# Will this change to a Trainium2 kernel pass its check?

The kernel runs 3 model parts in a row (pe, gru, lumina) on the 8 cores of one Trainium2 chip. It is written with Tile and Bass and kept as a source tree under src/, which a build step joins into one file. The check builds it, runs it in the instruction-level simulator with the race detector on, and compares the outputs with a reference. The source before the change passes.

## The change

~~~diff
--- a/src/pe/front.py
+++ b/src/pe/front.py
@@ -7,19 +7,19 @@
 def names(op, *numbers):
     return " ".join(f"{op}{n}" for n in numbers)
 LAST = attention.PER * len(attention.BLOCKS)
-PE = """H6 M H6 T0 H2 T1 H1 T2 B K0 T3 T4 x0 V0 Q0 T5 c0 c1 T6 c2 c3 K1 T7 T8 c4 c5 y0 T9 x1 k0 q0 K2 k1 V1 x2 k2
-        s0 V2 s1 s2 w0 V3 s3 w1 s4 w2 V4 s5 w3 s6 w4 Q1 s7 w5 s8 w6 y1 s9 w7 q1 Q2a s10 w8 Q2b s11 w9 s12 w10 y2
-        s13 w11 q2 """ + " ".join(f"s{n + 2} w{n}" for n in range(12, LAST - 2)) + f" w{LAST - 2} w{LAST - 1}"
-ACT = "T0 T1 W T2 B K0 T3 T4 V0 Q0 T5 c0 c1 T6 c2 c3 K1 T7 T8 c4 c5 T9 K2 V1 e0 V2 e1 e2 V3 e3 V4 e4 e5 Q1 e6 e7 e8 e9 Q2 " + names("e", *range(10, LAST))
-DVE = """S0 G0 S1 N0 G1 S2 N1 G2 A W N2 S3 G3 S4 N3 G4 S5 N4 G5 x0 S6 N5 G6 X0 S7 N6 G7 S8 N7 G8 S9 N8 G9 y0 N9
-         x1 Y0 X1 k0 q0 x2 X2 Z0 k1 k2 d0 y1 Y1 Z1 q1 d1 y2 Y2 Z2 q2 d2 d3 d4"""
+PE = """H6 M H14 T0 H7 T1 H6 T2 B K0 T3 T4 x0 V0 Q0 T5 c0 c1 T6 c2 c3 K1 T7 T8 c4 c5 y0 T9 x1 k0 q0 V1 K2 k1 V2 x2 k2
+        s0 V3 s1 s2 w0 V4 s3 w1 Q1 s4 w2 s5 w3 y1 s6 w4 Q2a q1 s7 w5 Q2b s8 w6 s9 w7 y2 s10 w8 s11 w9 q2
+        """ + " ".join(f"s{n + 2} w{n}" for n in range(10, LAST - 2)) + f" w{LAST - 2} w{LAST - 1}"
+ACT = "T0 T1 W T2 B K0 T3 T4 V0 Q0 T5 c0 c1 T6 c2 c3 K1 T7 T8 c4 c5 T9 V1 K2 V2 e0 V3 e1 e2 V4 e3 Q1 e4 e5 e6 e7 Q2 " + names("e", *range(8, LAST))
+DVE = """S0 G0 N0 S1 G1 S2 N1 G2 A W N2 S3 G3 S4 N3 G4 S5 N4 G5 x0 S6 N5 G6 X0 S7 N6 G7 S8 N7 G8 S9 N8 G9 y0 N9
+         x1 Y0 X1 k0 q0 x2 X2 Z0 k1 k2 y1 Y1 Z1 q1 d0 y2 Y2 Z2 q2 d1 d2 d3 d4"""
 POOL = "R0 R1 R2 R3 R4 D0 R5 D1 R6 D2 R7 D3 R8 R9 D4 D5"
 TURNS = Turns(pe=PE, act=ACT, dve=DVE)
 UNIT = {"K": 0, "Q": 1, "k": 0, "q": 1, "x": 0, "y": 1, "X": 0, "Y": 1}
 def section(tc, a, t, k, ins, stream):
     nc, tk = tc.nc, {}
     s = Sems(tc, "pf", own="ws fg fin", pe="bm tr ct pj rt nr pv st2 po fl qt", act="be ht cs qb vv ex ln qs",
-             dve="vec st ag hr t1 qc ro sq nk kb bd cl fm rc nd", pool="ve rs wo cd")
+             dve="vec st ag hr t1 qc ro sq nk kb bd cl fm rc nd", pool="ve rs wo cd bz")
     def pe(order):
         for op, i, part in steps(order):
             m = 2 * i + UNIT.get(op, 0)
@@ -97,6 +97,7 @@
         tk.update(load.second(nc, t, s, ins, stream, tk))
         tk.update(l_load.modulation(nc, t, ins, stream))
         tk.update(load.rows(nc, t, ins, stream))
+        s.bz.up(nc.gpsimd.memset(t["bvrow"][:, :], 0.0))
         pool(POOL)
         pe(PE)
         mod.silu(nc, a, t, s)
--- a/src/pe/ln_a.py
+++ b/src/pe/ln_a.py
@@ -21,8 +21,9 @@
     s.bm.up(pe.matmul(row, lhsT=one, rhs=t["braw"][:, 2, :], start=False, stop=True))
 def store_biases(nc, a, t, s):
     s.bm.wait(nc.scalar, 1)
+    s.bz.wait(nc.scalar, 1)
     nc.scalar.copy(t["beff"][:, 0:2], a.bank(5, 2))
-    s.be.up(nc.scalar.copy(t["bvrow"][:, :], a.bank(5, 128, rows=slice(0, 1), at=64)))
+    s.be.up(nc.scalar.copy(t["bvrow"][0:1, :], a.bank(5, 128, rows=slice(0, 1), at=64)))
 def scale_weights(nc, t, s, stream, tk, eng, chunks):
     s.vec.wait(eng, 1)
     for ticket in tk["w"]:
--- a/src/pe/plan.py
+++ b/src/pe/plan.py
@@ -30,7 +30,7 @@
     "K": ("D", 11776, (128, 1280), BF),
     "csdup": ("D", 19456, (128, 2, 10, 128), BF),
     "V": ("D", 14336, (128, 10, 192), BF),
-    "bvrow": ("D", 18176, (1, 128), BF),
+    "bvrow": ("D", 18176, (128, 128), BF),
     "braw": ("D", 28672, (1, 3, 128), BF),
     "sq0": ("D", 25600, (128, 512), BF),
     "sq1": ("D", 26624, (128, 512), BF),
--- a/src/pe/qkv.py
+++ b/src/pe/qkv.py
@@ -28,12 +28,13 @@
     s.cs.wait(nc.tensor, x - 1)
     s.be.wait(nc.tensor, 1)
     for n in range(w):
-        last = rope.transpose(nc, t["csdup"], j, tile + n, w, n, k.ident, a.bank(4 + x % 2, 128 * w))
+        last = nc.tensor.transpose(a.bank_bf(4 + x % 2, 128, at=128 * n), t["csdup"][:, j, tile + n, :], k.ident)
     s.ct.up(last)
 def store_block(nc, a, t, s, x):
     j, at, w, _ = block(x)
     s.ct.wait(nc.scalar, x + 1)
-    s.cs.up(nc.scalar.copy(t[("cosT", "sinT")[j]][:, at : at + 128 * w], a.bank(4 + x % 2, 128 * w)))
+    out = t[("cosT", "sinT")[j]][:, at : at + 128 * w].rearrange("q (p n) -> q p n", n=w)
+    s.cs.up(nc.scalar.copy(out, a.bank_bf(4 + x % 2, 128 * w).rearrange("q (n p) -> q p n", n=w)))
 def project(nc, a, t, s, turns, m, part=""):
     col, at, n, _ = unit(m)
     s.ws.wait(nc.tensor, 8)
@@ -114,7 +115,7 @@
         ps = a.bank(6 + v % 2, 128, at=128 * i)
         for ch in range(c.K):
             nc.tensor.matmul(ps, lhsT=t["hT"][:, ch, 128 * (2 * v + i) : 128 * (2 * v + i) + 128], rhs=t["wqkv"][:, 2, ch, :], start=ch == 0, stop=False)
-        last = nc.tensor.matmul(ps, lhsT=t["ones"][0:1, :], rhs=t["bvrow"][:, :], start=False, stop=True)
+        last = nc.tensor.matmul(ps, lhsT=t["ones"][:, :], rhs=t["bvrow"][:, :], start=False, stop=True)
     s.pv.up(last)
 def store_values(nc, a, t, s, v):
     s.pv.wait(nc.scalar, v + 1)
~~~

## Review

The change reorders PE, ACT and DVE programs, adds semaphore bz with a memset of bvrow, widens bvrow to 128 rows and moves the table transposes to bank_bf. First is front.py: which op letters map to which functions, and in which program order are the engines called?

~~~text
$ cat -n src/pe/front.py | sed -n '1,80p'
1	from src.common.sems import Sems, close
2	from src.common.turns import Turns, steps
3	from src.common.warm import warm
4	from src.lumina import load as l_load
5	from src.lumina import mod
6	from src.pe import attention, attention_true_max, ln_a, load, proj, qkv
7	def names(op, *numbers):
8	    return " ".join(f"{op}{n}" for n in numbers)
9	LAST = attention.PER * len(attention.BLOCKS)
10	PE = """H6 M H6 T0 H2 T1 H1 T2 B K0 T3 T4 x0 V0 Q0 T5 c0 c1 T6 c2 c3 K1 T7 T8 c4 c5 y0 T9 x1 k0 q0 K2 k1 V1 x2 k2
11	        s0 V2 s1 s2 w0 V3 s3 w1 s4 w2 V4 s5 w3 s6 w4 Q1 s7 w5 s8 w6 y1 s9 w7 q1 Q2a s10 w8 Q2b s11 w9 s12 w10 y2
12	        s13 w11 q2 """ + " ".join(f"s{n + 2} w{n}" for n in range(12, LAST - 2)) + f" w{LAST - 2} w{LAST - 1}"
13	ACT = "T0 T1 W T2 B K0 T3 T4 V0 Q0 T5 c0 c1 T6 c2 c3 K1 T7 T8 c4 c5 T9 K2 V1 e0 V2 e1 e2 V3 e3 V4 e4 e5 Q1 e6 e7 e8 e9 Q2 " + names("e", *range(10, LAST))
14	DVE = """S0 G0 S1 N0 G1 S2 N1 G2 A W N2 S3 G3 S4 N3 G4 S5 N4 G5 x0 S6 N5 G6 X0 S7 N6 G7 S8 N7 G8 S9 N8 G9 y0 N9
15	         x1 Y0 X1 k0 q0 x2 X2 Z0 k1 k2 d0 y1 Y1 Z1 q1 d1 y2 Y2 Z2 q2 d2 d3 d4"""
16	POOL = "R0 R1 R2 R3 R4 D0 R5 D1 R6 D2 R7 D3 R8 R9 D4 D5"
17	TURNS = Turns(pe=PE, act=ACT, dve=DVE)
18	UNIT = {"K": 0, "Q": 1, "k": 0, "q": 1, "x": 0, "y": 1, "X": 0, "Y": 1}
19	def section(tc, a, t, k, ins, stream):
20	    nc, tk = tc.nc, {}
21	    s = Sems(tc, "pf", own="ws fg fin", pe="bm tr ct pj rt nr pv st2 po fl qt", act="be ht cs qb vv ex ln qs",
22	             dve="vec st ag hr t1 qc ro sq nk kb bd cl fm rc nd", pool="ve rs wo cd")
23	    def pe(order):
24	        for op, i, part in steps(order):
25	            m = 2 * i + UNIT.get(op, 0)
26	            if op == "M":
27	                mod.turn_cond(nc, a, t, k, s, stream, tk)
28	            elif op == "T":
29	                ln_a.transpose(nc, a, t, k, s, i)
30	            elif op == "B":
31	                ln_a.biases(nc, a, t, s, stream, tk)
32	            elif op == "H":
33	                warm(nc, a, t, i, 7)
34	            elif op in "xy":
35	                qkv.norms(nc, a, t, k, s, TURNS, m)
36	            elif op == "c":
37	                qkv.table_block(nc, a, t, k, s, i)
38	            elif op == "V":
39	                qkv.values(nc, a, t, s, TURNS, i)
40	            elif op in "KQ":
41	                qkv.project(nc, a, t, s, TURNS, m, part)
42	            elif op in "sw":
43	                (attention.scores if op == "s" else attention.weigh)(nc, a, t, s, TURNS, i)
44	            else:
45	                qkv.rotate(nc, a, t, k, s, TURNS, m)
46	    def act(order):
47	        for op, i, _ in steps(order):
48	            if op == "W":
49	                ln_a.scale_weights(nc, t, s, stream, tk, nc.scalar, range(4))
50	            elif op == "T":
51	                ln_a.evacuate(nc, a, t, s, i)
52	            elif op == "B":
53	                ln_a.store_biases(nc, a, t, s)
54	            elif op == "c":
55	                qkv.store_block(nc, a, t, s, i)
56	            elif op == "V":
57	                qkv.store_values(nc, a, t, s, i)
58	            elif op == "e":
59	                attention.exponentials(nc, a, t, s, i)
60	            else:
61	                qkv.add_bias(nc, a, t, s, TURNS, 2 * i + UNIT[op])
62	    def dve(order):
63	        for op, i, _ in steps(order):
64	            m = 2 * i + UNIT.get(op, 0)
65	            if op == "S":
66	                ln_a.stats(nc, t, s, stream, tk, i)
67	            elif op == "G":
68	                ln_a.aggregate(nc, t, s, i)
69	            elif op == "N":
70	                ln_a.normalize(nc, t, s, i)
71	            elif op == "A":
72	                ln_a.gain(nc, t, s, stream, tk)
73	            elif op == "W":
74	                ln_a.scale_weights(nc, t, s, stream, tk, nc.vector, range(4, 8))
75	            elif op in "xy":
76	                qkv.square(nc, t, s, TURNS, m)
77	            elif op in "XY":
78	                qkv.maximum(nc, a, t, s, TURNS, m)
79	            elif op == "Z":
80	                qkv.bound(nc, t, s, TURNS, i)
~~~

Next is src/pe/qkv.py: which waits and increments stand in the projection, value and norm functions that the new orders move about?

~~~text
$ cat -n src/pe/qkv.py | sed -n '1,80p'
1	from concourse import mybir
2	from src.common import rope
3	from src.pe import config as c
4	AF = mybir.ActivationFunctionType
5	ALU = mybir.AluOpType
6	AX = mybir.AxisListType
7	OPS = ("KQ", "kq", "xy", "XY")
8	BANK = (2, 3, 2, 6, 2, 7)
9	TURN_BANK = (4, 5, 4, 6, 7, 7)
10	def unit(m):
11	    name = "Q" if m % 2 else "K"
12	    return (0 if m % 2 else 1), *c.GROUPS[name][m // 2], name
13	def group(name, row):
14	    return 2 * max(g for g, (at, _) in enumerate(c.GROUPS[name]) if at <= row) + (name == "Q")
15	def count(turns, engine, ops, m):
16	    return turns(engine, ops, ops[m % 2], m // 2)
17	def duplicate(nc, t, s, stream, tk, x):
18	    stream.need(nc.gpsimd, tk["cs"][x])
19	    j, _, w, tile = block(x)
20	    for h in range(2):
21	        last = rope.duplicate(nc, t["csrow"], t["csdup"], slice(tile, tile + w), j, h)
22	    s.cd.up(last)
23	def block(x):
24	    return x // 3, *((0, 4, 0), (512, 4, 4), (1024, 2, 8))[x % 3]
25	def table_block(nc, a, t, k, s, x):
26	    j, at, w, tile = block(x)
27	    s.cd.wait(nc.tensor, x + 1)
28	    s.cs.wait(nc.tensor, x - 1)
29	    s.be.wait(nc.tensor, 1)
30	    for n in range(w):
31	        last = rope.transpose(nc, t["csdup"], j, tile + n, w, n, k.ident, a.bank(4 + x % 2, 128 * w))
32	    s.ct.up(last)
33	def store_block(nc, a, t, s, x):
34	    j, at, w, _ = block(x)
35	    s.ct.wait(nc.scalar, x + 1)
36	    s.cs.up(nc.scalar.copy(t[("cosT", "sinT")[j]][:, at : at + 128 * w], a.bank(4 + x % 2, 128 * w)))
37	def project(nc, a, t, s, turns, m, part=""):
38	    col, at, n, _ = unit(m)
39	    s.ws.wait(nc.tensor, 8)
40	    s.ht.wait(nc.tensor, (at + n) // 128)
41	    if m in (2, 4):
42	        s.nk.wait(nc.tensor, count(turns, "dve", "XY", m - 2))
43	    s.vv.wait(nc.tensor, {3: 5, 5: 4}.get(m, 0))
44	    for ch in range(4 if part == "b" else 0, 4 if part == "a" else c.K):
45	        last = nc.tensor.matmul(a.bank(BANK[m], n), lhsT=t["wqkv"][:, col, ch, :], rhs=t["hT"][:, ch, at : at + n], start=ch == 0, stop=ch == c.K - 1, skip_group_check=True)
46	    if part != "a":
47	        s.pj.up(last)
48	def add_bias(nc, a, t, s, turns, m):
49	    col, at, n, _ = unit(m)
50	    s.be.wait(nc.scalar, 1)
51	    s.pj.wait(nc.scalar, count(turns, "pe", "KQ", m))
52	    s.qb.up(nc.scalar.activation(t["qk0"][:, col, at : at + n], a.bank(BANK[m], n), AF.Identity, bias=t["beff"][:, col : col + 1]))
53	def rotate(nc, a, t, k, s, turns, m):
54	    col, at, n, _ = unit(m)
55	    s.qb.wait(nc.tensor, count(turns, "act", "KQ", m))
56	    s.cs.wait(nc.tensor, 6)
57	    if m == 2:
58	        s.t1.wait(nc.tensor, count(turns, "dve", "kq", 0))
59	    elif m == 4:
60	        s.vv.wait(nc.tensor, 2)
61	    elif m in (3, 5):
62	        s.nk.wait(nc.tensor, count(turns, "dve", "XY", m))
63	    s.rt.up(nc.tensor.matmul(a.bank(TURN_BANK[m], n), lhsT=k.rot, rhs=t["qk0"][:, col, at : at + n], start=True, stop=True, skip_group_check=True))
64	def combine(nc, a, t, s, turns, m):
65	    col, at, n, name = unit(m)
66	    cols, turn = slice(at, at + n), count(turns, "dve", "kq", m)
67	    q, tmp = t["qk0"][:, col, cols], t["rope_tmp"][:, turn % 2, 0:n]
68	    s.cs.wait(nc.vector, 6)
69	    s.ro.wait(nc.vector, turn - 2)
70	    s.rt.wait(nc.vector, count(turns, "pe", "kq", m))
71	    s.t1.up(nc.vector.tensor_tensor(out=tmp, in0=a.bank(TURN_BANK[m], n), in1=t["sinT"][:, cols], op=ALU.mult))
72	    s.qc.up(nc.vector.tensor_tensor(out=q, in0=q, in1=t["cosT"][:, cols], op=ALU.mult))
73	    s.qc.wait(nc.vector, turn)
74	    s.ro.up(nc.vector.tensor_tensor(out=t[name][:, cols], in0=q, in1=tmp, op=ALU.add))
75	MARGIN = 1 + 1 / 64
76	K_ALL, Q_UNITS, OTHER, BIAS, LARGER = 3, 4, 8, 11, 14
77	def square(nc, t, s, turns, m):
78	    col, at, n, _ = unit(m)
79	    q = t["qk0"][:, col, at : at + n]
80	    s.qb.wait(nc.vector, count(turns, "act", "KQ", m))
~~~

The lines showed rotate, project and table_block with their waits: Q1 awaits vv 5, Q2 awaits vv 4, k2 awaits vv 2. Next is the rest of qkv.py: what do norms, maximum, bound, values and store_values wait for, and do fixed counts there depend on the order changed?

~~~text
$ cat -n src/pe/qkv.py | sed -n '74,122p'
74	    s.ro.up(nc.vector.tensor_tensor(out=t[name][:, cols], in0=q, in1=tmp, op=ALU.add))
75	MARGIN = 1 + 1 / 64
76	K_ALL, Q_UNITS, OTHER, BIAS, LARGER = 3, 4, 8, 11, 14
77	def square(nc, t, s, turns, m):
78	    col, at, n, _ = unit(m)
79	    q = t["qk0"][:, col, at : at + n]
80	    s.qb.wait(nc.vector, count(turns, "act", "KQ", m))
81	    if m > 1:
82	        s.nr.wait(nc.vector, count(turns, "pe", "xy", m - 2))
83	    s.sq.up(nc.vector.tensor_tensor(out=t[f"sq{m % 2}"][:, 0:n], in0=q, in1=q, op=ALU.mult))
84	def norms(nc, a, t, k, s, turns, m):
85	    n = unit(m)[2]
86	    s.sq.wait(nc.tensor, count(turns, "dve", "xy", m))
87	    s.nr.up(nc.tensor.matmul(a.bank(BANK[m], n), lhsT=k.head_mean, rhs=t[f"sq{m % 2}"][:, 0:n], start=True, stop=True, skip_group_check=True))
88	def maximum(nc, a, t, s, turns, m):
89	    n, at = unit(m)[2], (Q_UNITS if m % 2 else 0) + m // 2
90	    s.nr.wait(nc.vector, count(turns, "pe", "xy", m))
91	    s.nk.up(nc.vector.tensor_reduce(out=t["ksm"][:, at : at + 1], in_=a.bank(BANK[m], n), axis=AX.X, op=ALU.max))
92	def bound(nc, t, s, turns, u):
93	    v, x = nc.vector, t["ksm"]
94	    s.nk.wait(v, count(turns, "dve", "XY", 2 * u + 1))
95	    step = lambda inst: s.kb.wait(v, s.kb.up(inst))
96	    first = K_ALL if u == 0 else Q_UNITS + u
97	    n = Q_UNITS + u + 1 - first
98	    if u == 0:
99	        s.nk.wait(v, max(count(turns, "dve", "XY", m) for m in (0, 2, 4)))
100	        step(v.tensor_reduce(out=x[:, K_ALL : K_ALL + 1], in_=x[:, 0:3], axis=AX.X, op=ALU.max))
101	    for h in range(2):
102	        last = v.tensor_copy(x[64 * h : 64 * h + 64, OTHER : OTHER + n], x[64 - 64 * h : 128 - 64 * h, first : first + n])
103	    step(last)
104	    step(v.tensor_tensor(out=x[:, LARGER + 2 - n : LARGER + 2], in0=x[:, first : first + n], in1=x[:, OTHER : OTHER + n], op=ALU.max))
105	    s.bd.up(v.tensor_scalar(x[:, BIAS + u : BIAS + u + 1], x[:, LARGER + 1 : LARGER + 2], x[:, LARGER : LARGER + 1], -c.SCALE * c.HEAD / 2 * MARGIN, ALU.add, ALU.mult))
106	def values(nc, a, t, s, turns, v):
107	    if v == 3:
108	        s.t1.wait(nc.tensor, count(turns, "dve", "kq", 4))
109	    s.ws.wait(nc.tensor, 8)
110	    s.ht.wait(nc.tensor, 2 * v + 2)
111	    s.be.wait(nc.tensor, 1)
112	    s.vv.wait(nc.tensor, v - 1)
113	    for i in range(2):
114	        ps = a.bank(6 + v % 2, 128, at=128 * i)
115	        for ch in range(c.K):
116	            nc.tensor.matmul(ps, lhsT=t["hT"][:, ch, 128 * (2 * v + i) : 128 * (2 * v + i) + 128], rhs=t["wqkv"][:, 2, ch, :], start=ch == 0, stop=False)
117	        last = nc.tensor.matmul(ps, lhsT=t["ones"][0:1, :], rhs=t["bvrow"][:, :], start=False, stop=True)
118	    s.pv.up(last)
119	def store_values(nc, a, t, s, v):
120	    s.pv.wait(nc.scalar, v + 1)
121	    out = t["V"][:, 2 * v : 2 * v + 2, :].rearrange("p n (x d) -> p n x d", x=3)[:, :, 0::2, :]
122	    s.vv.up(nc.scalar.copy(out, a.bank(6 + v % 2, 256).rearrange("p (n x d) -> p n x d", n=2, x=2)))
~~~

The lines showed that values before the change reads row 0 of t["ones"] with t["bvrow"], where the diff makes it read all rows of both, and that V3 awaits t1 of k2. Next is the memory plan: which tiles lie in region D at bytes 18176 to 18431, and what shape does ones have?

~~~text
$ cat -n src/pe/plan.py | sed -n '1,63p'
1	from src.common.arena import BF, F32, I32
2	PLAN = {
3	    "x": ("A", 0, (128, 10, 1024), BF),
4	    "hT": ("A", 20480, (128, 8, 1280), BF),
5	    "wraw": ("A", 40960, (128, 3, 8, 128), BF),
6	    "wqkv": ("A", 47104, (128, 3, 8, 128), BF),
7	    "hrow0": ("A", 53248, (128, 1024), BF),
8	    "hrow1": ("A", 55296, (128, 1024), BF),
9	    "hrow2": ("D", 30720, (128, 1024), BF),
10	    "qk0": ("A", 57344, (128, 2, 1280), BF),
11	    "csrow": ("A", 62464, (128, 2, 10, 32), BF),
12	    "w_down": ("A", 0, (128, 32, 1024), BF),
13	    "w_up0": ("B", 0, (128, 8, 2048), BF),
14	    "w_up1": ("B", 32768, (128, 8, 2048), BF),
15	    "w_o": ("C", 0, (128, 8, 1024), BF),
16	    "vec": ("D", 3136, (128, 48), F32),
17	    "gain": ("D", 3328, (128, 8), F32),
18	    "gb_a": ("D", 3424, (128, 2, 8), BF),
19	    "mv": ("D", 3456, (128, 16, 2), F32),
20	    "rs": ("D", 3584, (128, 16), F32),
21	    "beff": ("D", 3648, (128, 4), F32),
22	    "raw": ("D", 3680, (128, 2, 12), F32),
23	    "ksm": ("D", 3360, (128, 16), F32),
24	    "fm": ("D", 3808, (128, 8), F32),
25	    "flag": ("D", 3840, (1, 1), I32),
26	    "fmx": ("D", 2912, (128, 2, 3), F32),
27	    "cosT": ("D", 4096, (128, 1280), BF),
28	    "sinT": ("D", 6656, (128, 1280), BF),
29	    "Q": ("D", 9216, (128, 1280), BF),
30	    "K": ("D", 11776, (128, 1280), BF),
31	    "csdup": ("D", 19456, (128, 2, 10, 128), BF),
32	    "V": ("D", 14336, (128, 10, 192), BF),
33	    "bvrow": ("D", 18176, (1, 128), BF),
34	    "braw": ("D", 28672, (1, 3, 128), BF),
35	    "sq0": ("D", 25600, (128, 512), BF),
36	    "sq1": ("D", 26624, (128, 512), BF),
37	    "rope_tmp": ("D", 32768, (128, 2, 512), BF),
38	    "PT": ("D", 19456, (128, 3, 1024), BF),
39	    "nmx": ("D", 27648, (128, 10, 2), BF),
40	    "nmT": ("D", 28160, (128, 256), BF),
41	    "rc": ("D", 30720, (128, 2, 256), F32),
42	    "cl": ("D", 61440, (128, 2, 256), F32),
43	    "send": ("D", 34816, (128, 8, 160), BF),
44	    "recv": ("D", 37376, (128, 8, 160), BF),
45	    "xo_g": ("D", 39936, (96, 1024), BF),
46	    "xo_e": ("D", 41984, (128, 512), BF),
47	    "bc_g": ("D", 43008, (128, 3, 1024), BF),
48	    "b_o": ("D", 49152, (1, 1024), BF),
49	    "bc_e": ("D", 53248, (128, 2, 512), BF),
50	    "xb_g": ("D", 55296, (96, 1024), F32),
51	    "xb_e": ("D", 59392, (128, 512), F32),
52	    "h2T": ("D", 61440, (128, 8, 160), BF),
53	    "ones": ("D", 64000, (128, 128), BF),
54	    "vrow": ("D", 64256, (48, 128), BF),
55	    "hid": ("D", 4096, (128, 32, 160), BF),
56	    "lb_o": ("D", 19456, (1, 1024), BF),
57	    "bb_g": ("D", 19456, (96, 1024), F32),
58	    "bb_e": ("D", 23552, (128, 512), F32),
59	    "h2_g": ("D", 25600, (96, 1024), BF),
60	    "h2_e": ("D", 27648, (128, 512), BF),
61	    "y_g": ("D", 28672, (96, 1024), BF),
62	    "y_e": ("D", 30720, (128, 512), BF),
63	}
~~~

In the plan bvrow holds D 18176 to 18431 alone: V ends at 14336 + 10*192*2 = 18176 and csdup begins at 19456; ones is (128, 128). Next is the tail of front.py: what stands ahead of the memset on Pool, and what closes the section?

~~~text
$ cat -n src/pe/front.py | sed -n '78,113p'
78	                qkv.maximum(nc, a, t, s, TURNS, m)
79	            elif op == "Z":
80	                qkv.bound(nc, t, s, TURNS, i)
81	            elif op == "d":
82	                attention.divide(nc, a, t, k, s, i)
83	            else:
84	                qkv.combine(nc, a, t, s, TURNS, m)
85	    def pool(order):
86	        for op, i, _ in steps(order):
87	            if op == "R":
88	                ln_a.rstd(nc, t, k, s, i)
89	            else:
90	                qkv.duplicate(nc, t, s, stream, tk, i)
91	    done = {}
92	    a.used.clear()
93	    attention_true_max.expect_to_skip(tc)
94	    with tc.tile_critical(name="pe_front", done=done):
95	        tk.update(l_load.cond(nc, t, ins, stream))
96	        tk.update(load.first(nc, t, ins, stream))
97	        tk.update(load.second(nc, t, s, ins, stream, tk))
98	        tk.update(l_load.modulation(nc, t, ins, stream))
99	        tk.update(load.rows(nc, t, ins, stream))
100	        pool(POOL)
101	        pe(PE)
102	        mod.silu(nc, a, t, s)
103	        nc.scalar.preload_act_table_set("natural_log_exp_and_others")
104	        act(ACT)
105	        dve(DVE)
106	        attention.report(nc, a, t, s)
107	        s.vv.wait(nc.sync, 5)
108	        s.ro.wait(nc.sync, 6)
109	        tk["w_mod"].append(l_load.w_mod(nc, t, ins, stream, 2))
110	        tk["w_down"] = load.down(nc, t, ins, stream, 1)
111	        proj.fold_scale(nc, t, s, stream, tk, qkv.count(TURNS, "dve", "kq", 4))
112	        close(nc, a, s, done, "dve act pe pool", [(s.fg, ["flag", "send"])])
113	    return tk
~~~

The lines showed the memset would come after the loads and before the Pool order, and close joins dve, act, pe and pool at the end. Next is arena.py: does bank_bf exist, what dtype and offset does it give, and does a.used track banks?

~~~text
$ cat -n src/common/arena.py | sed -n '1,50p'
1	from concourse import mybir
2	BF = mybir.dt.bfloat16
3	F32 = mybir.dt.float32
4	I32 = mybir.dt.int32
5	SIZE = {BF: 2, F32: 4, I32: 4}
6	REGIONS = {"A": (0, 65536), "B": (65536, 65536), "C": (131072, 16384), "D": (147456, 65344)}
7	TOTAL = 212800
8	BANK = 512
9	class Tensors(dict):
10	    def __init__(self, used):
11	        super().__init__()
12	        self.used = used
13	    def __getitem__(self, name):
14	        self.used.add(name)
15	        return super().__getitem__(name)
16	class Arena:
17	    def __init__(self, nc):
18	        self.nc = nc
19	        base = -(-nc.sbuf_base // 32) * 32
20	        self.slab = nc.alloc_sbuf_tensor("arena_slab", [128, TOTAL], mybir.dt.uint8)
21	        self.base = base
22	        self.pairs = [nc.alloc_psum_tensor(f"banks{2 * i}{2 * i + 1}", [128, 2 * BANK], F32) for i in range(4)]
23	        self.used = set()
24	        self.t = Tensors(self.used)
25	    def place(self, plan):
26	        for name, (region, offset, shape, dtype) in plan.items():
27	            start, room = REGIONS[region]
28	            size = SIZE[dtype]
29	            for n in shape[1:]:
30	                size *= n
31	            assert offset % 32 == 0 and offset + size <= room, (name, offset, size, room)
32	            assert name not in self.t, name
33	            self.t[name] = self.nc.alloc_sbuf_tensor_at(name, list(shape), dtype, offset=self.base + start + offset)
34	        return self.t
35	    def bank(self, i, cols=BANK, rows=slice(0, 128), at=0):
36	        start = BANK * (i % 2) + at
37	        assert start + cols <= 2 * BANK
38	        self.used.add(i // 2)
39	        return self.pairs[i // 2][rows, start : start + cols]
40	    def bank_bf(self, i, cols=2 * BANK, rows=slice(0, 128), at=0):
41	        return self.bank(i, cols // 2, rows, at // 2).bitcast(BF)
42	    def whole(self, *names):
43	        out = []
44	        for n in names:
45	            x = self.pairs[n] if isinstance(n, int) else dict.__getitem__(self.t, n)
46	            out.append(x[tuple(slice(None) for _ in x.shape)])
47	        return out
48	    def touched(self, *but):
49	        names = [n for n in self.used if n not in but]
50	        return self.whole(*sorted(names, key=str))
~~~

bank_bf exists and casts half as many F32 columns to bfloat16, so block n of a table starts at bfloat16 column 128*n. Next is rope.py: which column of the bank did the replaced transpose give to token p of tile n, and through what dtype?

~~~text
$ cat -n src/common/rope.py | sed -n '1,13p'
1	def load(stream, queue, source, csrow, j, blocks):
2	    tickets, tile = [], 0
3	    for at, w in blocks:
4	        src = source[at : at + 128 * w, :].rearrange("(p n) d -> p n d", n=w)
5	        tickets.append(stream.load(queue, csrow[:, j, tile : tile + w, :], src))
6	        tile += w
7	    return tickets
8	def duplicate(nc, csrow, out, tiles, j, h):
9	    n = tiles.stop - tiles.start
10	    dst = out[:, j, tiles, 64 * h : 64 * h + 64].rearrange("p n (i two) -> p n i two", two=2)
11	    return nc.gpsimd.tensor_copy(dst, csrow[:, j, tiles, :].unsqueeze(3).broadcast_to([128, n, 32, 2]))
12	def transpose(nc, dup, j, tile, w, n, ident, ps):
13	    return nc.tensor.matmul(ps[:, n :: w] if w > 1 else ps, lhsT=dup[:, j, tile, :], rhs=ident, start=True, stop=True, skip_group_check=True)
~~~

The replaced transpose put token p of tile n at column p*w + n, the same column the new copy in store_block fills from block n, column p. Where else in src are tensor.transpose, bank_bf, ident, bvrow, ones and csdup used, and with which shapes?

~~~text
$ grep -rnE 'tensor\.transpose|bank_bf|ident|bvrow|"ones"|csdup' src
src/pe/proj.py:25:        pe.matmul(place(a, own, n), lhsT=k.ident[0:m, 0:m], rhs=t["xo_" + own][:, cols], start=True, stop=False, skip_group_check=True)
src/pe/proj.py:27:            pe.matmul(place(a, own, n), lhsT=t["ones"][0:1, 0:96], rhs=t["lb_o"][:, cols], start=False, stop=False, skip_group_check=True)
src/pe/proj.py:30:                pe.matmul(a.bank(2, rows=slice(64 * f, 64 * f + 64)), lhsT=t["ones"][0:1, 0:64], rhs=t["lb_o"][:, 512 * f : 512 * f + 512], start=False, stop=False, skip_group_check=True)
src/pe/attention_true_max.py:26:            ps = a.bank_bf(4 + h, 128, rows=row)
src/pe/attention_true_max.py:27:            nc.tensor.transpose(ps, t["nmx"][:, i, h : h + 1], k.ident)
src/pe/attention_true_max.py:38:                nc.tensor.matmul(a.bank(pair + h, Q, at=Q * kt), lhsT=t["ones"][row, :], rhs=t["nmT"][row, :], start=False, stop=True)
src/pe/plan.py:31:    "csdup": ("D", 19456, (128, 2, 10, 128), BF),
src/pe/plan.py:33:    "bvrow": ("D", 18176, (1, 128), BF),
src/pe/plan.py:53:    "ones": ("D", 64000, (128, 128), BF),
src/pe/ln_m.py:12:    s.vt.up(nc.tensor.transpose(a.bank_bf(3, 48, at=64), t["vrow"][:, :], k.ident[0:48, 0:48]))
src/pe/ln_m.py:15:    s.vec.up(nc.scalar.copy(t["vec"][:, :], a.bank_bf(3, 48, at=64)))
src/pe/ln_m.py:55:            ps = a.bank_bf(4 + ch // 5, 96, at=128 * (ch % 5))
src/pe/ln_m.py:56:            last = nc.tensor.transpose(ps, h[:, 128 * ch : 128 * ch + 128], k.ident[0:96, 0:96])
src/pe/ln_m.py:62:            last = nc.tensor.transpose(a.bank_bf(3 - j // 2, 128, at=128 * (j % 2)), h[:, 128 * j : 128 * j + 128], k.ident)
src/pe/ln_m.py:77:            scale(nc, t, s, eng, ch, t["h2T"][:, ch, 0:96], a.bank_bf(4 + ch // 5, 96, at=128 * (ch % 5)))
src/pe/ln_m.py:81:                scale(nc, t, s, eng, 4 * f + j, t["h2T"][:, 4 * f + j, 96:160], a.bank_bf(3 - j // 2, 64, at=128 * (j % 2) + 64 * f))
src/pe/ln_a.py:13:    b_a, one = t["gb_a"][:, 1, :], t["ones"][0:1, 0:1]
src/pe/ln_a.py:25:    s.be.up(nc.scalar.copy(t["bvrow"][:, :], a.bank(5, 128, rows=slice(0, 1), at=64)))
src/pe/ln_a.py:54:    ps, h = a.bank_bf(i % 2), t[f"hrow{i % 3}"]
src/pe/ln_a.py:56:        last = nc.tensor.transpose(ps[:, 128 * ch : 128 * ch + 128], h[:, ch :: c.K], k.ident)
src/pe/ln_a.py:60:    ps = a.bank_bf(i % 2).rearrange("p (c r) -> p c r", c=c.K)
src/pe/attention.py:87:    s.fl.up(nc.tensor.matmul(a.bank(0, 128, rows=slice(0, 1)), lhsT=t["fm"][:, 5:6], rhs=k.ident32[:, :], start=True, stop=True))
src/pe/qkv.py:21:        last = rope.duplicate(nc, t["csrow"], t["csdup"], slice(tile, tile + w), j, h)
src/pe/qkv.py:31:        last = rope.transpose(nc, t["csdup"], j, tile + n, w, n, k.ident, a.bank(4 + x % 2, 128 * w))
src/pe/qkv.py:117:        last = nc.tensor.matmul(ps, lhsT=t["ones"][0:1, :], rhs=t["bvrow"][:, :], start=False, stop=True)
src/gru/drive.py:10:    s.se.up(nc.vector.tensor_copy(t["gsel"][0:96, :, 0:16], k.ident[0:96, 0:96].rearrange("p (t i) -> p t i", t=c.STEPS)))
src/gru/drive.py:13:        last = nc.tensor.transpose(a.bank_bf(5, 96, at=96 * q), t["y_g"][:, 128 * q : 128 * q + 128], k.ident[0:96, 0:96])
src/gru/drive.py:17:    s.xt.up(nc.vector.tensor_copy(t["gxT"][:, :, :].rearrange("p q i -> p (q i)"), a.bank_bf(5, 576)))
src/gru/drive.py:57:    nc.tensor.matmul(a.bank(3, 128), lhsT=part[:, 0:128], rhs=k.ident, start=start, stop=stop, skip_group_check=True)
src/gru/drive.py:59:        last = nc.tensor.matmul(a.bank(4, 128, rows=slice(64 * half, 64 * half + 64)), lhsT=part[:, 128:192], rhs=k.ident, start=start, stop=stop, skip_group_check=True)
src/schedule.py:27:    nc.vector.memset(t["ones"][:, :], 1.0)
src/common/warm.py:2:    ones = t["ones"][:, :].unsqueeze(1).broadcast_to([128, times, 128])
src/common/warm.py:4:        nc.tensor.matmul(a.bank(bank, 128 * times).rearrange("p (n c) -> p n c", n=times), lhsT=t["ones"][:, :], rhs=ones, start=True, stop=True)
src/common/arena.py:40:    def bank_bf(self, i, cols=2 * BANK, rows=slice(0, 128), at=0):
src/common/consts.py:5:MATS = ("ident", "rot", "head_mean", "pick0", "pick1")
src/common/consts.py:9:    "ident32": ("D", 1280, (128, 128), F32),
src/common/consts.py:19:        i32 = t["ident32"]
src/common/consts.py:22:        nc.vector.tensor_copy(self.ident, i32[:, :])
src/common/consts.py:32:        i32 = self.ident32
src/common/consts.py:39:        i32, v = self.ident32, nc.vector
(58 lines in all)
~~~

ones is filled whole at src/schedule.py line 27, so no row of it is unwritten, and the transpose form is used in src/pe/ln_m.py too. Next is ln_a.py in full: what do stats, aggregate, normalize, rstd, transpose, evacuate and biases await, since the DVE order moves N0 before S1?

~~~text
$ cat -n src/pe/ln_a.py | sed -n '1,61p'
1	from concourse import mybir
2	from src.common import norm
3	from src.pe import config as c
4	AF = mybir.ActivationFunctionType
5	ALU = mybir.AluOpType
6	def gain(nc, t, s, stream, tk):
7	    stream.need(nc.vector, tk["gb"][0])
8	    s.vec.up(nc.vector.tensor_copy(t["gain"][:, :], t["gb_a"][:, 0, :]))
9	def biases(nc, a, t, s, stream, tk):
10	    pe = nc.tensor
11	    for ticket in [tk["gb"][1]] + tk["w"] + tk["b"]:
12	        stream.need(pe, ticket)
13	    b_a, one = t["gb_a"][:, 1, :], t["ones"][0:1, 0:1]
14	    for m in range(2):
15	        for ch in range(c.K):
16	            pe.matmul(a.bank(5, 1, at=m), lhsT=t["wraw"][:, m, ch, :], rhs=b_a[:, ch : ch + 1], start=ch == 0, stop=False)
17	        pe.matmul(a.bank(5, 1, at=m), lhsT=t["braw"][:, m, :], rhs=one, start=False, stop=True)
18	    row = a.bank(5, 128, rows=slice(0, 1), at=64)
19	    for ch in range(c.K):
20	        pe.matmul(row, lhsT=b_a[:, ch : ch + 1], rhs=t["wraw"][:, 2, ch, :], start=ch == 0, stop=False)
21	    s.bm.up(pe.matmul(row, lhsT=one, rhs=t["braw"][:, 2, :], start=False, stop=True))
22	def store_biases(nc, a, t, s):
23	    s.bm.wait(nc.scalar, 1)
24	    nc.scalar.copy(t["beff"][:, 0:2], a.bank(5, 2))
25	    s.be.up(nc.scalar.copy(t["bvrow"][:, :], a.bank(5, 128, rows=slice(0, 1), at=64)))
26	def scale_weights(nc, t, s, stream, tk, eng, chunks):
27	    s.vec.wait(eng, 1)
28	    for ticket in tk["w"]:
29	        stream.need(eng, ticket)
30	    for ch in chunks:
31	        out, w, g = t["wqkv"][:, :, ch, :], t["wraw"][:, :, ch, :], t["gain"][:, ch : ch + 1]
32	        if eng is nc.scalar:
33	            s.ws.up(eng.activation(out, w, AF.Copy, scale=g))
34	        else:
35	            s.ws.up(eng.tensor_scalar(out, w, g, None, ALU.mult))
36	def stats(nc, t, s, stream, tk, i):
37	    stream.need(nc.vector, tk["x", i])
38	    raw = t["raw"][:, i % 2, :]
39	    for j in range(2):
40	        s.st.up(nc.vector.bn_stats(out=raw[:, 6 * j : 6 * j + 6], in_=t["x"][:, i, 512 * j : 512 * j + 512]))
41	def aggregate(nc, t, s, i):
42	    s.st.wait(nc.vector, 2 * i + 2)
43	    s.ag.up(nc.vector.bn_aggr(out=t["mv"][:, i, :], in_=t["raw"][:, i % 2, :]))
44	def rstd(nc, t, k, s, i):
45	    s.ag.wait(nc.gpsimd, i + 1)
46	    s.rs.up(norm.rstd(nc, t["mv"][:, i, 1:2], t["rs"][:, i : i + 1], k.mhalf[:, 0:1], c.EPS, s.ve))
47	def normalize(nc, t, s, i):
48	    s.rs.wait(nc.vector, i + 1)
49	    s.tr.wait(nc.vector, i - 2)
50	    s.hr.up(norm.normalize(nc, t[f"hrow{i % 3}"][:, :], t["x"][:, i, :], t["mv"][:, i, 0:1], t["rs"][:, i : i + 1]))
51	def transpose(nc, a, t, k, s, i):
52	    s.hr.wait(nc.tensor, i + 1)
53	    s.ht.wait(nc.tensor, i - 1)
54	    ps, h = a.bank_bf(i % 2), t[f"hrow{i % 3}"]
55	    for ch in range(c.K):
56	        last = nc.tensor.transpose(ps[:, 128 * ch : 128 * ch + 128], h[:, ch :: c.K], k.ident)
57	    s.tr.up(last)
58	def evacuate(nc, a, t, s, i):
59	    s.tr.wait(nc.scalar, i + 1)
60	    ps = a.bank_bf(i % 2).rearrange("p (c r) -> p c r", c=c.K)
61	    s.ht.up(nc.scalar.copy(t["hT"][:, :, 128 * i : 128 * i + 128], ps))
~~~

ln_a.py showed that the transpose, norm and row counts stay consistent. Next is attention.py, lines 1 to 80: which scores, exponentials and weigh steps await d or which other steps, now that d0 follows q1?

~~~text
$ cat -n src/pe/attention.py | sed -n '1,80p'
1	from concourse import mybir
2	from src.common import attend
3	from src.common.warm import warm
4	from src.pe import config as c
5	from src.pe.qkv import BIAS, count, group
6	AF = mybir.ActivationFunctionType
7	ALU = mybir.AluOpType
8	AX = mybir.AxisListType
9	BLOCKS = (0, 256, 512, 768, 1024)
10	Q, PER = 256, 5
11	FLOOR, UNSAFE = 2.0**-60, 2.0**-58
12	def head(h):
13	    return slice(64 * h, 64 * h + 64)
14	def pair_of(n):
15	    return (0, 4)[n % 2]
16	def scores(nc, a, t, s, turns, n):
17	    b = n // PER
18	    units = (group("Q", BLOCKS[b]), group("K", 256 * (n % PER)))
19	    s.ex.wait(nc.tensor, n - 1)
20	    s.ro.wait(nc.tensor, max(count(turns, "dve", "kq", m) for m in units))
21	    if n == 0:
22	        s.ht.wait(nc.tensor, 10)
23	    if n == 1:
24	        s.t1.wait(nc.tensor, max(count(turns, "dve", "kq", m) for m in (1, 2)))
25	    q = slice(BLOCKS[b], BLOCKS[b] + Q)
26	    for kt in range(2):
27	        j = 2 * (n % PER) + kt
28	        for h in range(2):
29	            last = nc.tensor.matmul(a.bank(pair_of(n) + h, Q, at=Q * kt), lhsT=t["K"][head(h), 128 * j : 128 * j + 128], rhs=t["Q"][head(h), q], start=True, stop=True, skip_group_check=True)
30	    s.st2.up(last)
31	def exponentials(nc, a, t, s, n):
32	    u = group("Q", BLOCKS[n // PER]) // 2
33	    s.bd.wait(nc.scalar, u + 1)
34	    s.st2.wait(nc.scalar, n + 1)
35	    s.po.wait(nc.scalar, n - 2)
36	    s.ex.up(nc.scalar.activation(t["PT"][:, n % 3, :], a.bank(pair_of(n), 1024), AF.Exp, bias=t["ksm"][:, BIAS + u : BIAS + u + 1], scale=c.SCALE))
37	def weigh(nc, a, t, s, turns, n):
38	    b = n // PER
39	    s.ex.wait(nc.tensor, n + 1)
40	    if n % PER == 0:
41	        s.nd.wait(nc.tensor, 2 * b - 2)
42	    if n in (0, PER):
43	        s.nk.wait(nc.tensor, count(turns, "dve", "XY", 4 if n == 0 else 1))
44	    s.vv.wait(nc.tensor, min(n + 1, 5))
45	    for kt in range(2):
46	        j = 2 * (n % PER) + kt
47	        for h in range(2):
48	            last = nc.tensor.matmul(a.bank(2 + b % 2, Q, at=Q * h), lhsT=t["V"][:, j, 64 * h : 64 * h + 128], rhs=t["PT"][:, n % 3, 512 * h + Q * kt : 512 * h + Q * kt + Q],
49	                                    start=j == 0 and h == 0, stop=j == c.TILES - 1, skip_group_check=True)
50	    s.po.up(last)
51	def slots(t, b, h):
52	    at = BLOCKS[b]
53	    if at < c.FIRST:
54	        return t["send"][head(h), at // 64 : at // 64 + 4, c.G :], lambda x: x.rearrange("p (r i) -> p r i", r=4)
55	    step = (at - c.FIRST) // 128
56	    out = t["send"][head(h), :, 0 : c.G].rearrange("p r (t i) -> p t r i", t=6)[:, step : step + 2, :, :]
57	    return out, lambda x: x.rearrange("p (t r i) -> p t r i", t=2, r=8)
58	def divide(nc, a, t, k, s, b):
59	    v, bank, last = nc.vector, 2 + b % 2, b + 1 == len(BLOCKS)
60	    s.po.wait(v, PER * b + PER)
61	    cl, rc = t["cl"][:, b % 2, :], t["rc"][:, b % 2, :]
62	    for h in range(2):
63	        s.cl.up(v.tensor_scalar(cl[head(h)], a.bank(bank, Q, rows=head(1 - h), at=Q * h), FLOOR, None, ALU.max))
64	    s.cl.wait(v, 2 * b + 2)
65	    s.fm.up(v.tensor_reduce(out=t["fm"][:, b : b + 1], in_=cl, axis=AX.X, op=ALU.min))
66	    if last:
67	        s.cl.wait(nc.scalar, 2 * b + 2)
68	        s.rc.wait(nc.scalar, b - 1)
69	        s.nd.wait(nc.scalar, 2 * b - 2)
70	        s.ln.wait(nc.scalar, s.ln.up(attend.log_sums(nc, cl, rc)))
71	        s.ln.up(attend.inverse(nc, rc))
72	        cross_minimum(nc, a, t, k, s)
73	        s.ln.wait(v, 2)
74	    else:
75	        s.rc.up(v.reciprocal(rc, cl))
76	        s.rc.wait(v, b + 1)
77	    for h in range(2):
78	        out, cut = slots(t, b, h)
79	        s.nd.up(attend.weigh(nc, out, cut(a.bank(bank, Q, rows=head(h), at=Q * h)), cut(rc[head(h)])))
80	def cross_minimum(nc, a, t, k, s):
~~~

Next is config.py: what are the groups, the block sizes and the constants that set the counts?

~~~text
$ cat -n src/pe/config.py | sed -n '1,9p'
1	ROWS, D, HEADS, HEAD, HIDDEN = 1280, 1024, 16, 64, 4096
2	TILES = ROWS // 128
3	K = D // 128
4	EPS = 1e-5
5	SCALE = 0.125
6	FIRST = 512
7	G, E = 96, 64
8	STEPS, SEQ = 6, 16
9	GROUPS = {"K": ((0, 256), (256, 512), (768, 512)), "Q": ((0, 512), (512, 256), (768, 512))}
~~~

Next is turns.py: how is the turn of an op counted within the order of an engine?

~~~text
$ cat -n src/common/turns.py | sed -n '1,15p'
1	def steps(program):
2	    for step in program.split():
3	        part = step[-1] if step[-1] in "ab" and len(step) > 1 else ""
4	        yield step[0], int(step[1 : len(step) - len(part)] or 0), part
5	class Turns:
6	    def __init__(self, **programs):
7	        self.programs = {e: list(steps(p)) for e, p in programs.items()}
8	    def __call__(self, engine, ops, op, number):
9	        n = 0
10	        for o, i, part in self.programs[engine]:
11	            if o in ops and part != "a":
12	                n += 1
13	                if (o, i) == (op, number):
14	                    return n
15	        raise KeyError((engine, op, number))
~~~

By the lines of attention.py, qkv.py, turns.py and config.py, the waits of the reordered w, s, e, q and d steps are mostly on semaphores that other engines raise, so the orders have to be followed across engines. Does the check accept the changed orders, the zeroed bvrow and the bfloat16 transposes, or does one wait fail to meet its increment?

## Verdict

1. The change reorders PE, ACT and DVE, widens bvrow to 128 rows with a Pool memset, and moves table transposes to bank_bf.
2. Memory: V ends at 14336 + 10*192*2 = 18176; bvrow ends at 18432. The pe plan puts no other tile in that range. src/schedule.py line 27 fills ones whole.
3. The memset raises bz, ACT awaits bz before copying row 0, and values awaits be.
4. Tables: token p of tile n went to column p*w + n in src/common/rope.py line 13; the new copy permutes n and p to the same column. Banks 4 and 5 keep cs, ct and be.
5. Bank 7: k2 awaits vv 2, V3 awaits t1 of k2, Q2a awaits vv 4. Bank 6: Q1 awaits vv 5, q1 awaits nk of Y1. Between Q2a and Q2b, q1 writes bank 6, s7 banks 4 and 5, w5 bank 3.
6. Deadlock weighs most. d0 follows q1; q1 needs Y1 and Q1, whose ACT step follows e3. d0 needs w4, which precedes Q2a. w10 awaits nd 2 and stands after q2, which needs Y2, after d0. s10 needs ro of q1. No cycle appears.
7. A pass is likely.

Forecast: passes.

## The check

~~~text
tile_stack_pe_gru_lumina.py: 50 modules, 2190 lines
Relative error of output 0 in the simulator: 3.135e-03
Relative error of output 1 in the simulator: 4.560e-03
Relative error of output 2 in the simulator: 5.021e-03
1 passed
~~~

## What the pass rests on

The check passed, so the changed orders, the zeroed bvrow and the transposes hold. The wait of Q1 for vv 5 in src/pe/qkv.py guards bank 6, which V4 fills and Q1 overwrites. With only s3 and w1 now between V4 and Q1 on PE, does the kernel fail once that wait alone is gone?

Bank 6 holds the values of V4 until ACT copies them into t["V"] and raises vv to 5; Q1 then overwrites the same bank. Before the change, s5, w3, s6 and w4 stood between V4 and Q1 on PE, and w4 awaited vv 5 as well. Now s3 awaits ex 2 and w1 awaits ex 2 and vv 2, both raised before V4 on ACT. The vv 5 wait in project is thus what orders Q1 behind the copy. Without it, Q1 should write bank 6 while ACT may still read it, a data race.

~~~diff
--- a/src/pe/qkv.py
+++ b/src/pe/qkv.py
@@ -41,7 +41,7 @@
     s.ht.wait(nc.tensor, (at + n) // 128)
     if m in (2, 4):
         s.nk.wait(nc.tensor, count(turns, "dve", "XY", m - 2))
-    s.vv.wait(nc.tensor, {3: 5, 5: 4}.get(m, 0))
+    s.vv.wait(nc.tensor, {5: 4}.get(m, 0))
     for ch in range(4 if part == "b" else 0, 4 if part == "a" else c.K):
         last = nc.tensor.matmul(a.bank(BANK[m], n), lhsT=t["wqkv"][:, col, ch, :], rhs=t["hT"][:, ch, at : at + n], start=ch == 0, stop=ch == c.K - 1, skip_group_check=True)
     if part != "a":
~~~

Data race: the race detector likely stops the run with RaceCondition on bank 6 (the pair banks67), between the Q1 product on PE and the ACT copy of V4 in store_values.

~~~text
tile_stack_pe_gru_lumina.py: 50 modules, 2190 lines
E   concourse.bass_interp.WorkerRaceCondition: Worker process crashed during simulation: 1 (exit code 1), 2 (exit code 1), 3 (exit code 1), 4 (exit code 1), 5 (exit code 1), 6 (exit code 1), 7 (exit code 1), 8 (exit code 1)
E   Worker 1 raised bass_rust.PsumBankConflict: PSUM bank conflict (core 0): PE WRITE(banks67) and the earlier Activation READ(banks67) both use PSUM bank 6, partitions 0-31, and nothing orders them: the earlier instruction is Activation instruction #41 and engine PE is only synchronized with Activation instructions through #39. Two engines may not access one 2048-byte PSUM bank within the same 32-partition quadrant at the same time, reads included and whether or not their bytes overlap (here partitions 0-127 on Activation and 0-127 on PE): the bank is one single-ported RAM per partition and the hardware does not arbitrate. On trn2 the NEFF runs to completion and NRT reports TRAINIUM_NC_ERROR_TYPE_PSUM_COLLISION (NRT_EXEC_COMPLETED_WITH_ERR, code 1004), a colliding read can return corrupted data and a colliding Activation or DVE write is mostly dropped; measured for every pairing of a PE write, an Activation read or write and a DVE read or write in one block, clean across quadrants and across banks. Order the two with a semaphore wait, or put them on different banks. (neuron-cc's sch
E   Prior Instruction I-1120 : ACT TensorCopy wait:S[pe_6]>=5 out=[dt.bfloat16@timed_kernel/V_135_set+1536:[[1920, 128], [192, 2], [128, 2], [1, 64]]] in=[dt.float32@banks67_set:[[1024, 128], [1, 256]]]  update:S[act_4]++1 layer=timed_kernel
E   Current Instruction I-816 :  PE Matmult out=[dt.float32@banks67_set:[[1024, 128], [1, 256]]] in=[dt.bfloat16@timed_kernel/hT_107_set+512:[[10240, 128], [1, 256]], dt.bfloat16@timed_kernel/wqkv_109_set:[[3072, 128], [1, 128]]] start_tensor_calc=True stop_tensor_calc=False tile_size=(128, 128) tile_position=(0, 0)  layer=timed_kernel
E   Prior READ AP: PhysicalAccessPattern(ap=[[1024, 128], [1, 256]], offset=0, dtype=dt.float32, dynamic_ap_info=None, memref='banks67', memsetref='banks67_set', shape_register=None, bass_ap=None)
E   Current WRITE AP: PhysicalAccessPattern(ap=[[1024, 128], [1, 256]], offset=0, dtype=dt.float32, dynamic_ap_info=None, memref='banks67', memsetref='banks67_set', shape_register=None, bass_ap=None)
E   Prior Instruction Traceback:
E     File "test_sim_stack_pe_gru_lumina.py", line 1161, in test_tile_stack_pe_gru_lumina
E       _rtest()
E     File "test_sim_stack_pe_gru_lumina.py", line 867, in test_tile_stack_pe_gru_lumina
E       _ret = tile_stack_pe_gru_lumina_kernel(tc, ins, outs)
E     File "src/main.py:8, in tile_stack_pe_gru_lumina_kernel
E       schedule__run(tc, ins, outs)
E     File "src/schedule.py:40, in schedule__run
E       tk, pid = common_exchange__scatter(tc, [(t["recv"][:, :, :], t["send"][:, :, :])], body=before_mix)
E     File "src/common/exchange.py:6, in common_exchange__scatter
E       made = body()
E     File "src/schedule.py:34, in before_mix
E       tk = pe_front__section(tc, a, t, k, ins, stream)
E     File "src/pe/front.py:105, in pe_front__section
E       act(pe_front__ACT)
E     File "src/pe/front.py:57, in act
E       pe_qkv__store_values(nc, a, t, s, i)
E     File "src/pe/qkv.py:123, in pe_qkv__store_values
E       s.vv.up(nc.scalar.copy(out, a.bank(6 + v % 2, 256).rearrange("p (n x d) -> p n x d", n=2, x=2)))
E   Current Instruction Traceback:
E     File "test_sim_stack_pe_gru_lumina.py", line 1161, in test_tile_stack_pe_gru_lumina
E       _rtest()
E     File "test_sim_stack_pe_gru_lumina.py", line 867, in test_tile_stack_pe_gru_lumina
E       _ret = tile_stack_pe_gru_lumina_kernel(tc, ins, outs)
E     File "src/main.py:8, in tile_stack_pe_gru_lumina_kernel
E       schedule__run(tc, ins, outs)
E     File "src/schedule.py:40, in schedule__run
E       tk, pid = common_exchange__scatter(tc, [(t["recv"][:, :, :], t["send"][:, :, :])], body=before_mix)
E     File "src/common/exchange.py:6, in common_exchange__scatter
E       made = body()
E     File "src/schedule.py:34, in before_mix
E       tk = pe_front__section(tc, a, t, k, ins, stream)
E     File "src/pe/front.py:102, in pe_front__section
E       pe(pe_front__PE)
...
E       pe_qkv__project(nc, a, t, s, pe_front__TURNS, m, part)
E     File "src/pe/qkv.py:46, in pe_qkv__project
E       last = nc.tensor.matmul(a.bank(pe_qkv__BANK[m], n), lhsT=t["wqkv"][:, col, ch, :], rhs=t["hT"][:, ch, at : at + n], start=ch == 0, stop=ch == pe_config__K - 1, skip_group_check=True)
E   (The other workers' errors are in this exception's `raised`, and on stderr.)
1 failed
~~~

## Why

In src/pe/front.py the new PE order leaves only s3 and w1 between V4 and Q1; V4 and Q1 both write bank 6 (banks67). In src/pe/qkv.py, project makes Q1 await vv 5, which store_values raises with the ACT copy of V4. With that wait alone removed, the run failed: worker 1 raised PsumBankConflict, because PE wrote bank 6 while synchronized with Activation only through #39 and the copy that reads the bank was #41. The runs do not isolate the zeroed bvrow with bz, the bfloat16 table transposes or the other reordered steps; they passed together. To carry away: Q1's overwrite of bank 6 held where PE awaited vv 5 after V4 and before Q1, and failed where no such wait stood there.

Read before the verdict: src/pe/front.py:1-80, src/pe/qkv.py:1-80, src/pe/qkv.py:74-122, src/pe/plan.py:1-63, src/pe/front.py:78-113, src/common/arena.py:1-50, src/common/rope.py:1-13, src/pe/ln_a.py:1-61, src/pe/attention.py:1-80, src/pe/config.py:1-9, src/common/turns.py:1-15.
